# Will this change to a Trainium2 kernel pass its check?

The kernel runs 3 model parts in a row (swinl, fnetl, tinyllama) on the 8 cores of one Trainium2 chip. It is written with Tile and Bass and kept as a source tree under src/, which a build step joins into one file. The check builds it, runs it in the instruction-level simulator with the race detector on, and compares the outputs with a reference. The source before the change passes.

## The change

~~~diff
--- a/src/common/banks.py
+++ b/src/common/banks.py
@@ -7,7 +7,7 @@
         self.held = tc.tile_pool(name="banks", bufs=1, space=bass.MemoryType.PSUM)
         self.pool = self.held.__enter__()
         self.use(ALL_BANKS)
-        self.pairs = 0
+        self.pairs = 1
     def use(self, banks):
         self.ring, self.turn = list(banks), 0
     def _next(self):
--- a/src/swinl/load.py
+++ b/src/swinl/load.py
@@ -9,13 +9,13 @@
     width = src.shape[1]
     view = bass.AP(src, heads[0] * width + c.POS - 127 - P, [[1, 32], [width, len(heads)], [1, c.BIAS]])
     return [(tile, tile[0:32, :, :], view)]
-def spread_bias(net, i, on_act):
+def spread_bias(net, i, on_act, quarters):
     bias = net[f"s_bias{i}"]
-    for a in range(1, 4):
+    for a in quarters:
         copy = net.nc.scalar.copy if a in on_act else net.nc.vector.tensor_copy
         copy(bias[32 * a : 32 * a + 32, :, 0 : 3 * P], bias[0:32, :, 32 * a : 32 * a + 3 * P])
 def load_qkv(net):
-    return [load for w in (c.WK, c.WQ, c.WV) for load in w.loads(net)]
+    return [load for w in (c.WQ, c.WK, c.WV) for load in w.loads(net)]
 def load_wo(net):
     return c.WO.loads(net)
 def clear_rows(net):
--- a/src/swinl/qkv.py
+++ b/src/swinl/qkv.py
@@ -26,16 +26,16 @@
         for t in range(2):
             nc.tensor.transpose(bank[:, t, :], feature_cols(hn[:, t, :], k), net["ident"][:])
         gain_and_bias(net, hT[:, k], bank[:], "swinl_g_a", "swinl_b_a", k, k in (1, 3))
-def project_k(net, j, between):
+def project_k(net, j):
     nc, hT, kT, cols = net.nc, net["s_hT"], net.tile("s_kT"), slice(j * P, (j + 1) * P)
     bank = net.banks.f32(2, P)
     accumulate(nc, bank[:], [(c.WK.at(net, k, cols), hT[:, k]) for k in range(c.KD)])
-    between()
     nc.scalar.activation(kT[:, j], bank[:], ACT.Identity, bias=net.vec.col(net, "swinl_b_k", j))
-def project_q(net, j):
+def project_q(net, j, between=lambda: None):
     nc, hT, qT, cols = net.nc, net["s_hT"], net.tile("s_qT"), slice(j * P, (j + 1) * P)
     bank = net.banks.f32(2, P)
     accumulate(nc, bank[:], [(c.WQ.at(net, k, cols), hT[:, k]) for k in range(c.KD)])
+    between()
     for t, half in enumerate((net.peer, net.own)):
         nc.vector.tensor_scalar(qT[:, j, t, :], bank[:, ds(half, 1), :].rearrange("p a t -> p (a t)"),
                                 net.vec.col(net, "swinl_b_q", j), c.SCALE, ALU.add, ALU.mult)
--- a/src/swinl/run.py
+++ b/src/swinl/run.py
@@ -9,12 +9,12 @@
 def start(net, stream):
     first, early, late, _ = net.vec.groups
     qkv = s_load.load_qkv(net)
+    build_zeros(net)
     net.read_core([ENG.PE, ENG.DVE, ENG.Pool])
     stream.issue("first", s_load.load_x(net) + qkv[:1] + early.loads(net) + qkv[1:])
+    preload(net, ACT.Exp)
     stream.issue("bias", first.loads(net) + s_load.load_bias(net, 0) + s_load.load_bias(net, 1), queue=net.nc.scalar)
-    build_zeros(net)
     build_first(net)
-    preload(net, ACT.Exp)
     s_load.clear_rows(net)
     stream.issue("attention", s_load.load_wo(net) + s_load.load_rows(net) + late.loads(net))
     stream.issue("mlp", s_load.load_mlp(net))
@@ -26,13 +26,17 @@
     ex = net.ex
     _, early, late, last = net.vec.groups
     s_qkv.turn_in(net)
-    for j in range(3):
-        s_qkv.project_k(net, j, lambda: j or early.turn(net))
-    s_load.spread_bias(net, 0, ())
-    s_load.spread_bias(net, 1, (2, 3))
-    for j in range(2):
-        s_qkv.project_q(net, j)
+    s_qkv.project_q(net, 0, lambda: early.turn(net))
+    s_load.spread_bias(net, 0, (), range(1, 2))
+    s_qkv.project_q(net, 1)
+    s_load.spread_bias(net, 0, (), range(2, 4))
+    s_qkv.project_k(net, 0)
+    s_qkv.project_k(net, 1)
+    s_load.spread_bias(net, 1, (2, 3), range(2, 3))
+    s_qkv.project_k(net, 2)
+    s_load.spread_bias(net, 1, (2, 3), range(3, 4))
     s_qkv.project_v(net, 0)
+    s_load.spread_bias(net, 1, (2, 3), range(1, 2))
     net.banks.use(range(2))
     attend.soften(net, 0, 0)
     s_qkv.project_q(net, 2)
~~~

## Review

The diff sets Banks.pairs to 1, swaps WQ and WK loads, and reorders projections in src/swinl/run.py. Starting from the hunk in src/common/banks.py: which banks do f32, pair and other takers draw from, and what does the counter pairs decide?

~~~text
$ cat -n src/common/banks.py | sed -n '1,60p'
1	from concourse import bass
2	from src.common.base import BF, F32, P
3	BANK_BYTES = 2048
4	ALL_BANKS = range(8)
5	class Banks:
6	    def __init__(self, tc):
7	        self.held = tc.tile_pool(name="banks", bufs=1, space=bass.MemoryType.PSUM)
8	        self.pool = self.held.__enter__()
9	        self.use(ALL_BANKS)
10	        self.pairs = 0
11	    def use(self, banks):
12	        self.ring, self.turn = list(banks), 0
13	    def _next(self):
14	        bank = self.ring[self.turn % len(self.ring)]
15	        self.turn += 1
16	        return bank
17	    def _tile(self, shape, dtype, bank, name):
18	        return self.pool.tile([P, *shape], dtype, name=name, tag=name, offset=bank * BANK_BYTES)
19	    def f32(self, *shape):
20	        bank = self._next()
21	        return self._tile(shape, F32, bank, f"bank{bank}")
22	    def bf16(self, *shape):
23	        bank = self._next()
24	        return self._tile(shape, BF, bank, f"bank{bank}")
25	    def two(self, *shape):
26	        self.pairs += 1
27	        bank = 2 + 2 * (self.pairs % 3)
28	        return self._tile(shape, F32, bank, f"pair{bank}")
29	    def close(self):
30	        self.held.__exit__(None, None, None)
~~~

Lines 19-28 answer it: two() steps pairs and takes bank 2 + 2*(pairs % 3), so the first pair moves from bank 4 to bank 6; f32 and bf16 follow the ring. From the hunk in src/swinl/run.py: which bank allocations precede the first pair, and what order do start and the body impose?

~~~text
$ cat -n src/swinl/run.py | sed -n '1,80p'
1	from src.common.banks import ALL_BANKS
2	from src.common.base import ACT, ENG
3	from src.common.consts import build_first, build_rest, build_zeros
4	from src.common.filler import warm
5	from src.common.tables import preload
6	from src.fnetl import load as f_load
7	from src.swinl import attend, load as s_load, mlp as s_mlp, proj as s_proj, qkv as s_qkv
8	from src.tinyllama import config as t_config, load as t_load, mlp as t_mlp
9	def start(net, stream):
10	    first, early, late, _ = net.vec.groups
11	    qkv = s_load.load_qkv(net)
12	    net.read_core([ENG.PE, ENG.DVE, ENG.Pool])
13	    stream.issue("first", s_load.load_x(net) + qkv[:1] + early.loads(net) + qkv[1:])
14	    stream.issue("bias", first.loads(net) + s_load.load_bias(net, 0) + s_load.load_bias(net, 1), queue=net.nc.scalar)
15	    build_zeros(net)
16	    build_first(net)
17	    preload(net, ACT.Exp)
18	    s_load.clear_rows(net)
19	    stream.issue("attention", s_load.load_wo(net) + s_load.load_rows(net) + late.loads(net))
20	    stream.issue("mlp", s_load.load_mlp(net))
21	    warm(net, 11)
22	    s_qkv.norm_in(net, lambda: first.turn(net))
23	    build_rest(net)
24	    net.nc.gpsimd.memset(net.tile("t_got")[:], 0.0)
25	def swin(net, stream):
26	    ex = net.ex
27	    _, early, late, last = net.vec.groups
28	    s_qkv.turn_in(net)
29	    for j in range(3):
30	        s_qkv.project_k(net, j, lambda: j or early.turn(net))
31	    s_load.spread_bias(net, 0, ())
32	    s_load.spread_bias(net, 1, (2, 3))
33	    for j in range(2):
34	        s_qkv.project_q(net, j)
35	    s_qkv.project_v(net, 0)
36	    net.banks.use(range(2))
37	    attend.soften(net, 0, 0)
38	    s_qkv.project_q(net, 2)
39	    attend.soften(net, 0, 1)
40	    s_qkv.project_v(net, 1)
41	    attend.soften(net, 0, 2)
42	    mixes = f_load.load_mix(net)
43	    stream.issue("cos", f_load.load_rows(net) + last.loads(net) + mixes[:2])
44	    steps = [(t, g) for t in range(2) for g in range(4)]
45	    for i, (t, g) in enumerate(steps):
46	        turned = attend.turn(net, t, g)
47	        if i + 3 < len(steps):
48	            attend.soften(net, *steps[i + 3])
49	        if (t, g) == (1, 2):
50	            stream.issue("sin", mixes[2:] + f_load.load_mlp(net), gate=turned)
51	        warm(net, g < 2)
52	        if g == 3:
53	            attend.mix(net, t)
54	            if t == 0:
55	                s_proj.peer_tokens(net)
56	                ex.swap("att", net["s_att_in"][:], net["s_att"][:])
57	                s_proj.residual_in(net)
58	    net.banks.use(ALL_BANKS)
59	    preload(net, ACT.Gelu_apprx_tanh)
60	    stream.issue("gate", t_load.load_gate(net))
61	    late.turn(net)
62	    s_proj.own_tokens(net)
63	    warm(net, 9)
64	    s_proj.norm_mid(net)
65	    warm(net, 2)
66	    ex.swap("h2", net["s_h2_in"][:], net["s_h2T"][:])
67	    t_mlp.clear(net, t_config.BLOCKS[:1])
68	    stream.issue("down_0", t_load.load_down(net, t_config.BLOCKS[:1]))
69	    s_mlp.up(net, 1)
70	    s_mlp.own(net, 0)
71	    last.turn(net)
72	    net.nc.gpsimd.memset(net.tile("f_pq")[:], 0.0)
73	    s_mlp.up(net, 0)
74	    for n in range(2):
75	        s_mlp.partial(net, n)
76	        ex.swap(f"part{n}", net[f"s_part_in{n}"][:], net[f"s_part{n}"][:])
77	    s_mlp.finish(net, 0)
78	    s_mlp.own(net, 1)
79	    s_mlp.finish(net, 1)
80	def send_rows(net, quarters):
~~~

Line 30 turns early inside the first project_k, line 36 narrows the ring to banks 0 and 1, and attend.soften follows; pair takers were not shown here. From the early.turn call in the src/swinl/run.py hunk: what do project_v and the transposes read and which banks do they take?

~~~text
$ cat -n src/swinl/qkv.py | sed -n '1,62p'
1	from src.common.base import ACT, ALU, P, ds
2	from src.common.matmul import accumulate
3	from src.common.norms import finish_stats, row_apply, row_stats
4	from src.swinl import config as c
5	def feature_cols(x, k):
6	    return x[:, k :: c.KD]
7	def gain_and_bias(net, dst, src, gain, bias, k, on_act):
8	    gain, bias = net.vec.col(net, gain, k), net.vec.col(net, bias, k)
9	    if on_act:
10	        net.nc.scalar.activation(dst, src, ACT.Identity, bias=bias, scale=gain)
11	    else:
12	        net.nc.vector.tensor_scalar(dst, src, gain, bias, ALU.mult, ALU.add)
13	def norm_in(net, between):
14	    nc, x, hn = net.nc, net["s_x"], net.tile("s_hn")
15	    stats, mv = net.tile("s_stats"), net.tile("s_mv")
16	    for t in range(2):
17	        row_stats(nc, x[:, t, :], stats[:, 2 * t : 2 * t + 2, :])
18	        finish_stats(net, stats[:, 2 * t : 2 * t + 2, :], mv[:, 2 * t : 2 * t + 2], c.EPS)
19	    between()
20	    for t in range(2):
21	        row_apply(nc, hn[:, t, :], x[:, t, :], mv[:, 2 * t : 2 * t + 2])
22	def turn_in(net):
23	    nc, hn, hT = net.nc, net["s_hn"], net.tile("s_hT")
24	    for k in range(c.KD):
25	        bank = net.banks.bf16(2, P)
26	        for t in range(2):
27	            nc.tensor.transpose(bank[:, t, :], feature_cols(hn[:, t, :], k), net["ident"][:])
28	        gain_and_bias(net, hT[:, k], bank[:], "swinl_g_a", "swinl_b_a", k, k in (1, 3))
29	def project_k(net, j, between):
30	    nc, hT, kT, cols = net.nc, net["s_hT"], net.tile("s_kT"), slice(j * P, (j + 1) * P)
31	    bank = net.banks.f32(2, P)
32	    accumulate(nc, bank[:], [(c.WK.at(net, k, cols), hT[:, k]) for k in range(c.KD)])
33	    between()
34	    nc.scalar.activation(kT[:, j], bank[:], ACT.Identity, bias=net.vec.col(net, "swinl_b_k", j))
35	def project_q(net, j):
36	    nc, hT, qT, cols = net.nc, net["s_hT"], net.tile("s_qT"), slice(j * P, (j + 1) * P)
37	    bank = net.banks.f32(2, P)
38	    accumulate(nc, bank[:], [(c.WQ.at(net, k, cols), hT[:, k]) for k in range(c.KD)])
39	    for t, half in enumerate((net.peer, net.own)):
40	        nc.vector.tensor_scalar(qT[:, j, t, :], bank[:, ds(half, 1), :].rearrange("p a t -> p (a t)"),
41	                                net.vec.col(net, "swinl_b_q", j), c.SCALE, ALU.add, ALU.mult)
42	def project_v(net, t):
43	    nc, hT, v = net.nc, net["s_hT"], net.tile("s_v")
44	    nc.gpsimd.memset(v[:, t, :, c.HD : c.HD + 1], 1.0)
45	    bank = net.banks.f32(c.C)
46	    accumulate(nc, bank[:], [(hT[:, k, t], c.WV.at(net, k)) for k in range(c.KD)])
47	    nc.scalar.copy(v[:, t, :, 0 : c.HD], bank[:].rearrange("p (h e) -> p h e", e=c.HD))
~~~

The run file names net.vec.groups with first, early, late and last but not their members. From early.turn and net.vec in the diff: where do the classes behind vec, turn, spread_bias, two, s_bias, and WK or WQ sit across src/?

~~~text
$ grep -rnE 'banks\.two|spread_bias|s_bias|c\.W[QKV]\b|^W[QKVO]+ |read_core|def turn\(|def preload|\.col\(|build_zeros' src
src/swinl/config.py:19:    "swinl_pos_bias": ("hbm", None), "swinl_w_o": ("hbm", None),
src/swinl/config.py:25:WQ = Weight("s_wq", "swinl_w_q", KD, C, 6, major="row")
src/swinl/config.py:26:WK = Weight("s_wk", "swinl_w_k", KD, C, 6, major="row")
src/swinl/config.py:27:WV = Weight("s_wv", "swinl_w_v", KD, C, 6, major="row")
src/swinl/config.py:28:WO = Weight("s_wo", "swinl_w_o", KC, D, 3)
src/swinl/mlp.py:13:        return lambda bank: nc.scalar.activation(hid[:, n, :], bank[:], ACT.Gelu_apprx_tanh, bias=net.vec.col(net, "swinl_b_up", n))
src/swinl/plan.py:6:    for w in (c.WQ, c.WK, c.WV):
src/swinl/plan.py:12:        add(f"s_bias{i}", [P, len(heads), c.BIAS], BF, "s_load", "s_attn")
src/swinl/run.py:3:from src.common.consts import build_first, build_rest, build_zeros
src/swinl/run.py:12:    net.read_core([ENG.PE, ENG.DVE, ENG.Pool])
src/swinl/run.py:15:    build_zeros(net)
src/swinl/run.py:31:    s_load.spread_bias(net, 0, ())
src/swinl/run.py:32:    s_load.spread_bias(net, 1, (2, 3))
src/swinl/attend.py:15:        bias = net[f"s_bias{i}"][:, head - c.BIAS_HEADS[i][0], ds(half * P, 2 * P)]
src/swinl/attend.py:22:    two = net.banks.two(4, 2 * P)
src/swinl/attend.py:29:def turn(net, t, g):
src/swinl/load.py:8:    tile, src, heads = net.tile(f"s_bias{i}"), net.ins["swinl_pos_bias"], c.BIAS_HEADS[i]
src/swinl/load.py:12:def spread_bias(net, i, on_act):
src/swinl/load.py:13:    bias = net[f"s_bias{i}"]
src/swinl/load.py:18:    return [load for w in (c.WK, c.WQ, c.WV) for load in w.loads(net)]
src/swinl/qkv.py:8:    gain, bias = net.vec.col(net, gain, k), net.vec.col(net, bias, k)
src/swinl/qkv.py:32:    accumulate(nc, bank[:], [(c.WK.at(net, k, cols), hT[:, k]) for k in range(c.KD)])
src/swinl/qkv.py:34:    nc.scalar.activation(kT[:, j], bank[:], ACT.Identity, bias=net.vec.col(net, "swinl_b_k", j))
src/swinl/qkv.py:38:    accumulate(nc, bank[:], [(c.WQ.at(net, k, cols), hT[:, k]) for k in range(c.KD)])
src/swinl/qkv.py:41:                                net.vec.col(net, "swinl_b_q", j), c.SCALE, ALU.add, ALU.mult)
src/swinl/qkv.py:46:    accumulate(nc, bank[:], [(hT[:, k, t], c.WV.at(net, k)) for k in range(c.KD)])
src/common/tables.py:1:def preload(net, func):
src/common/consts.py:13:def build_zeros(net):
src/common/vectors.py:26:    def turn(self, net):
src/common/vectors.py:50:        return self.of[name].col(net, name, j)
src/common/exchange.py:19:    def turn(self, name, got, sent):
src/common/net.py:10:    def read_core(self, engines=None):
src/tinyllama/mlp.py:16:        gain = net.vec.col(net, "tinyllama_g_m", k)
src/fnetl/mlp.py:12:        out, bias = hid[:, j, :].rearrange("p (r t) -> p r t", r=8), net.vec.col(net, "fnetl_b_m0up", j)
src/fnetl/mlp.py:25:                             bias=net.vec.col(net, "fnetl_b_m0up", j))
src/fnetl/run.py:16:    net.read_core()
~~~

The grep places two() at src/swinl/attend.py:22 alone in src/, with bias tiles read at line 15. The file qkv.py takes one ring bank per turn_in chunk and per projection, so the bank a late projection holds depends on order. From line 22: who writes and reads the pair, and which bias does each soften touch?

~~~text
$ cat -n src/swinl/attend.py | sed -n '1,60p'
1	from src.common.base import ACT, ALU, AX, P, ds
2	from src.common.colnorm import widen
3	from src.common.filler import warm
4	from src.common.turns import transpose_blocks
5	from src.swinl import config as c
6	GROUPS = [[(0, 0), (1, 0), (0, 1), (1, 1)], [(0, 2), (1, 2), (0, 3), (1, 3)], [(2, 0), (2, 1)], [(2, 2), (2, 3)]]
7	PLACE = {4 * chunk + i: (g, s) for g, heads in enumerate(GROUPS) for s, (chunk, i) in enumerate(heads)}
8	def slots(g):
9	    return [(s, 4 * chunk + i, chunk, i) if len(GROUPS[g]) == 4 else (2 * s, 4 * chunk + i, chunk, i)
10	            for s, (chunk, i) in enumerate(GROUPS[g])]
11	def scores(net, t, g, out):
12	    nc, half = net.nc, net.own if t == 0 else net.peer
13	    for s, head, _, _ in slots(g):
14	        i = head // len(c.BIAS_HEADS[0])
15	        bias = net[f"s_bias{i}"][:, head - c.BIAS_HEADS[i][0], ds(half * P, 2 * P)]
16	        nc.tensor.matmul(out[:, s, :], net["flip"][:], bias, start=s % 2 == 0, stop=False, skip_group_check=True)
17	    for s, _, chunk, i in sorted(slots(g), key=lambda x: (x[2], x[3])):
18	        rows = slice(32 * i, 32 * i + 32)
19	        nc.tensor.matmul(out[:, s, :], net["s_qT"][rows, chunk, t], net["s_kT"][rows, chunk], start=False, stop=True, skip_group_check=True)
20	def soften(net, t, g):
21	    nc, nmax, p = net.nc, net.tile(f"s_nmax{t}"), net.tile(f"s_p{g}")
22	    two = net.banks.two(4, 2 * P)
23	    scores(net, t, g, two)
24	    each, (chunk, i) = len(GROUPS[g]) // 2, GROUPS[g][0]
25	    out = nmax[:].rearrange("p (ch i) -> p i ch", i=4)[:, i : i + 2, chunk : chunk + each]
26	    nc.vector.tensor_reduce(out, two[:].rearrange("p (b s) r -> p b s r", b=2)[:, :, :each], AX.X, ALU.max, negate=True)
27	    for j, (s, head, _, _) in enumerate(slots(g)):
28	        nc.scalar.activation(p[:, j].rearrange("p a b -> p (a b)"), two[:, s, :], ACT.Exp, bias=nmax[:, head : head + 1])
29	def turn(net, t, g):
30	    nc, p, pT, n = net.nc, net[f"s_p{g}"], net.tile(f"s_pT{g}"), 2 * len(GROUPS[g])
31	    bank = net.banks.bf16(n, P)
32	    transpose_blocks(nc, bank, [p[:, i // 2, i % 2, :] for i in range(n)], net["ident"])
33	    return (nc.scalar.copy if (t, g) == (0, 1) else nc.vector.tensor_copy)(pT[:].rearrange("p h r t -> p (h r) t"), bank[:])
34	def mix(net, t):
35	    nc, inv, m, out = net.nc, net.tile(f"s_sum{t}"), net.tile(f"s_mix{t}"), net.tile(f"s_mixT{t}")
36	    bank = net.banks.f32(c.HEADS, c.HD + 1)
37	    for head in range(c.HEADS):
38	        g, s = PLACE[head]
39	        for r in range(2):
40	            nc.tensor.matmul(bank[:, head, :], net[f"s_pT{g}"][:, s, r], net["s_v"][:, r, head, :], start=r == 0, stop=r == 1)
41	    warm(net, 3)
42	    nc.vector.reciprocal(inv[:], bank[:, :, c.HD])
43	    nc.vector.tensor_tensor(m[:].rearrange("p (h e) -> p h e", e=c.HD), bank[:, :, 0 : c.HD],
44	                            inv[:].unsqueeze(2).broadcast_to([P, c.HEADS, c.HD]), ALU.mult)
45	    bank = net.banks.bf16(c.KC, P)
46	    transpose_blocks(nc, bank, [m[:, j * P : (j + 1) * P] for j in range(c.KC)], net["ident"])
47	    warm(net, 2)
48	    nc.vector.tensor_tensor(out[:], bank[:], widen(net.vec.cols(net, "swinl_b_v"), P), ALU.add)
~~~

The same grep places Vectors.turn at src/common/vectors.py:26 and a col accessor at line 50. From the early.turn call that the diff moves into project_q: which bank does turn take, what does it write, and which names belong to early?

~~~text
$ cat -n src/common/vectors.py | sed -n '1,60p'
1	from src.common.base import BF, F32, P
2	class Vectors:
3	    def __init__(self, group, row=(), tile=()):
4	        self.group, self.row, self.tile, self.at, n = group, row, tile, {}, 0
5	        for name, length in [*tile, *row]:
6	            assert length % P == 0
7	            self.at[name] = (n, length // P)
8	            n += length // P
9	        self.turned = sum(length // P for _, length in tile)
10	        self.n = n
11	    def plan(self, plan, first, last):
12	        if self.tile:
13	            plan.add(self.group + "_raw", [P, P], BF, first, last)
14	        if self.row:
15	            plan.add(self.group + "_row", [P, self.n - self.turned], BF, first, last)
16	        plan.add(self.group + "_cols", [P, self.n], F32, first, last)
17	    def loads(self, net):
18	        out = []
19	        for name, _ in self.row:
20	            row, (r, k) = net.tile(self.group + "_row"), self.at[name]
21	            out.append((row, row[:, r - self.turned : r - self.turned + k], net.ins[name].rearrange("(p k) -> p k", p=P)))
22	        for name, _ in self.tile:
23	            raw, (r, k) = net.tile(self.group + "_raw"), self.at[name]
24	            out.append((raw, raw[r : r + k, :], net.ins[name].rearrange("(a b) -> a b", b=P)))
25	        return out
26	    def turn(self, net):
27	        nc, cols = net.nc, net.tile(self.group + "_cols")
28	        if self.row:
29	            nc.vector.tensor_copy(cols[:, self.turned :], net[self.group + "_row"][:, : self.n - self.turned])
30	        if self.turned:
31	            bank = net.banks.bf16(P)
32	            nc.tensor.transpose(bank[:, : self.turned], net[self.group + "_raw"][: self.turned, :],
33	                                net["ident"][: self.turned, : self.turned])
34	            nc.vector.tensor_copy(cols[:, : self.turned], bank[:, : self.turned])
35	    def col(self, net, name, j=0):
36	        r, k = self.at[name]
37	        assert j < k
38	        return net[self.group + "_cols"][:, r + j : r + j + 1]
39	    def cols(self, net, name):
40	        r, k = self.at[name]
41	        return net[self.group + "_cols"][:, r : r + k]
42	class VectorSet:
43	    def __init__(self, *groups):
44	        self.groups = groups
45	        self.of = {name: g for g in groups for name in g.at}
46	    def plan(self, plan, first, last):
47	        for g in self.groups:
48	            g.plan(plan, first, last)
49	    def col(self, net, name, j=0):
50	        return self.of[name].col(net, name, j)
51	    def cols(self, net, name):
52	        return self.of[name].cols(net, name)
~~~

attend.py:22 takes a two-bank pair that attend.py:13-19 fills on PE and attend.py:26-28 empties on DVE and ScalarE; vectors.py:26-34 takes one ring bank, but group names were not shown. From warm, preload and issue in run.py: which src/ lines take banks or place tiles?

~~~text
$ grep -rnE 'banks\.|def (tile|warm|issue|read_core|preload|build_\w+|loads|at|accumulate)\b|Vectors\(|VectorSet\(|"swinl_[bg]_(k|q|a)"|KD ?=|KD,|tile_pool' src
src/swinl/proj.py:9:    bank = net.banks.f32(c.HALF)
src/swinl/proj.py:42:        bank = net.banks.bf16(2, P)
src/swinl/config.py:5:KD = D // 128
src/swinl/config.py:18:    "swinl_b_q": ("hbm",), "swinl_b_k": ("hbm",), "swinl_b_v": ("hbm",),
src/swinl/config.py:22:FIRST = dict(row=[("swinl_g_a", D), ("swinl_b_a", D)])
src/swinl/config.py:23:EARLY = dict(tile=[("swinl_b_k", C), ("swinl_b_q", C), ("swinl_b_v", C)])
src/swinl/config.py:25:WQ = Weight("s_wq", "swinl_w_q", KD, C, 6, major="row")
src/swinl/config.py:26:WK = Weight("s_wk", "swinl_w_k", KD, C, 6, major="row")
src/swinl/config.py:27:WV = Weight("s_wv", "swinl_w_v", KD, C, 6, major="row")
src/swinl/config.py:29:WU = Weight("s_wu", "swinl_w_up", KD, H, 2, major="row")
src/swinl/mlp.py:18:    bank = net.banks.f32(c.HALF)
src/swinl/plan.py:18:    add("s_hT", [P, c.KD, 2, P], BF, "s_load", "s_qkv")
src/swinl/plan.py:33:    add("s_h2T", [P, c.KD, P], BF, "s_proj", "s_out")
src/swinl/plan.py:41:    plan.add("s_h2_in", [P, c.KD, P], BF, first, "s_up")
src/swinl/run.py:36:    net.banks.use(range(2))
src/swinl/run.py:58:    net.banks.use(ALL_BANKS)
src/swinl/attend.py:22:    two = net.banks.two(4, 2 * P)
src/swinl/attend.py:31:    bank = net.banks.bf16(n, P)
src/swinl/attend.py:36:    bank = net.banks.f32(c.HEADS, c.HD + 1)
src/swinl/attend.py:45:    bank = net.banks.bf16(c.KC, P)
src/swinl/qkv.py:25:        bank = net.banks.bf16(2, P)
src/swinl/qkv.py:28:        gain_and_bias(net, hT[:, k], bank[:], "swinl_g_a", "swinl_b_a", k, k in (1, 3))
src/swinl/qkv.py:31:    bank = net.banks.f32(2, P)
src/swinl/qkv.py:34:    nc.scalar.activation(kT[:, j], bank[:], ACT.Identity, bias=net.vec.col(net, "swinl_b_k", j))
src/swinl/qkv.py:37:    bank = net.banks.f32(2, P)
src/swinl/qkv.py:41:                                net.vec.col(net, "swinl_b_q", j), c.SCALE, ALU.add, ALU.mult)
src/swinl/qkv.py:45:    bank = net.banks.f32(c.C)
src/schedule.py:29:    vec = VectorSet(Vectors("vf", **s_config.FIRST), Vectors("va", **s_config.EARLY), Vectors("vb", **s_config.LATE), Vectors("vc", tile=f_config.VECTORS + t_config.VECTORS))
src/common/filler.py:5:def warm(net, n):
src/common/filler.py:7:        bank = net.banks.f32(COLS)
src/common/arena.py:32:        self.held = tc.tile_pool(name="arena", bufs=1)
src/common/arena.py:34:    def tile(self, name):
src/common/colnorm.py:10:    bank = net.banks.f32(t)
src/common/colnorm.py:16:    bank = net.banks.f32(1)
src/common/colnorm.py:23:    out = net.banks.f32(t)
src/common/banks.py:7:        self.held = tc.tile_pool(name="banks", bufs=1, space=bass.MemoryType.PSUM)
src/common/stream.py:7:    def issue(self, name, loads, gate=None, queue=None):
src/common/tables.py:1:def preload(net, func):
src/common/consts.py:13:def build_zeros(net):
src/common/consts.py:15:def build_first(net):
(82 lines in all)
~~~

The grep puts b_k, b_q and b_v in EARLY (config.py:23), called va at schedule.py:29, so the moved turn precedes each column read. From preload and build_zeros in the run.py hunk, and warm in run.py: what does src/common do in arena.py?

~~~text
$ grep -rnE 'memset|iota|affine|nc\.|net\.|self\.|return|^def|    def|for |if ' src/common/arena.py
5:    def __init__(self, stages):
6:        self.order = {s: i for i, s in enumerate(stages)}
7:        self.entries = {}
8:    def add(self, name, shape, dtype, born, dies, at=None):
9:        assert name not in self.entries, name
11:        self.entries[name] = dict(name=name, shape=shape, dtype=dtype, need=need,
12:                                  born=self.order[born], dies=self.order[dies], at=at)
13:    def place(self):
15:        todo = sorted(self.entries.values(), key=lambda e: (e["at"] is None, -(e["dies"] - e["born"]) * e["need"], e["name"]))
16:        for e in todo:
17:            busy = sorted((f["at"], f["at"] + f["need"]) for f in placed if f["born"] <= e["dies"] and e["born"] <= f["dies"])
18:            if e["at"] is None:
20:                for lo, hi in busy:
21:                    if at + e["need"] <= lo:
27:        return max(e["at"] + e["need"] for e in placed)
29:    def __init__(self, tc, plan):
30:        self.plan = plan
31:        self.top = plan.place()
32:        self.held = tc.tile_pool(name="arena", bufs=1)
33:        self.pool = self.held.__enter__()
34:    def tile(self, name):
35:        e = self.plan.entries[name]
36:        return self.pool.tile(list(e["shape"]), e["dtype"], name=name, tag=name, offset=e["at"])
37:    def close(self):
38:        self.held.__exit__(None, None, None)
~~~

Lines 13-36 answer for arena.py alone: stage lifetimes place tiles and the diff changes none; filler.py, tables.py, consts.py and stream.py were not shown. From the pool.tile calls with tag and offset in banks.py and arena.py: how does the library order tiles of different tags that share bytes?

~~~text
$ grep -rnE 'overlap|offset: |offset is not None|def tile_pool|def tile\(|def release|deadlock|def allocate' lib/concourse
(library or docs, not printed)
~~~

The grep showed no rule for shared bytes; it pointed to lib/concourse/tile_rust.pyi:111-174, where tile, its offset and release stand. The run.py hunk moves preload ahead of build_first: which tile does preload read, which builder makes it, and how does stream.issue queue its work?

~~~text
$ grep -rnE 'def (preload|build_zeros|build_first|issue|read_core|warm|__getitem__)|ENG\.|zero|net\.tile\(|nc\.(scalar|sync|gpsimd)|queue|dma|gate|banks\.f32\(COLS' src/common
src/common/filler.py:4:    plan.add("zeros", [P, COLS], BF, first, last)
src/common/filler.py:5:def warm(net, n):
src/common/filler.py:7:        bank = net.banks.f32(COLS)
src/common/filler.py:9:            net.nc.tensor.matmul(bank[:], net["zeros"][:, :P], net["zeros"][:], start=True, stop=True)
src/common/colnorm.py:20:    nc.gpsimd.tensor_tensor(small[:t, 1:2], small[:t, 0:1], net["minus_half"][:t, 0:1], ALU.pow)
src/common/colnorm.py:29:    nc.scalar.copy(zb, z)
src/common/colnorm.py:34:        nc.scalar.activation(sq[:, half], c[:, half], ACT.Square)
src/common/stream.py:7:    def issue(self, name, loads, gate=None, queue=None):
src/common/stream.py:8:        tc, queue = self.net.tc, queue or self.net.nc.sync
src/common/stream.py:16:                    queue.dma_start(dst, src).then_inc(sem, 16)
src/common/stream.py:18:            if gate is not None:
src/common/stream.py:19:                after(tc, section, gate, f"stream batch {name} is gated")
src/common/tables.py:1:def preload(net, func):
src/common/tables.py:2:    scratch = net.tile("act_scratch")
src/common/tables.py:3:    net.nc.scalar.activation(scratch[:, 0:1], net["zeros"][:, 0:1], func)
src/common/consts.py:13:def build_zeros(net):
src/common/consts.py:14:    net.nc.vector.memset(net.tile("zeros")[:], 0.0)
src/common/consts.py:15:def build_first(net):
src/common/consts.py:16:    net.nc.gpsimd.memset(net.tile("minus_half")[:], -0.5)
src/common/consts.py:17:    make_identity(net.nc, net.tile("ident")[:])
src/common/consts.py:19:    nc, flip = net.nc, net.tile("flip")
src/common/consts.py:20:    nc.gpsimd.memset(flip[:], 0.0)
src/common/consts.py:21:    nc.gpsimd.affine_select(out=flip[:], in_=flip[:], compare_op=ALU.not_equal, fill=1.0, base=1 - P,
src/common/consts.py:23:    nc.gpsimd.memset(net.tile("ones_row")[:], 1.0)
src/common/consts.py:24:    nc.gpsimd.memset(net.tile("mean_bf")[:], 1.0 / 1024)
src/common/consts.py:25:    make_identity(nc, net.tile("ident_f32")[:])
src/common/vectors.py:20:            row, (r, k) = net.tile(self.group + "_row"), self.at[name]
src/common/vectors.py:23:            raw, (r, k) = net.tile(self.group + "_raw"), self.at[name]
src/common/vectors.py:27:        nc, cols = net.nc, net.tile(self.group + "_cols")
src/common/weights.py:16:        net.nc.gpsimd.memset(net.tile(f"{self.name}.rest")[self.rest :, 0, :], 0.0)
src/common/weights.py:19:            tile = net.tile(f"{self.name}.rest")
src/common/weights.py:22:        tile = net.tile(f"{self.name}.{i}")
src/common/exchange.py:16:        return self.cc.remote_dma_broadcast_einops(every, mine, remote_sem=self.sem(name), repeat="R p f -> S p R f")
src/common/exchange.py:18:        return self.cc.remote_dma_broadcast_einops(every, mine, remote_sem=self.sem(name), repeat="R p f -> S (R p) f")
src/common/exchange.py:20:        return self.cc.remote_dma_broadcast_einops(got, sent, remote_sem=self.sem(name), rearrange="R P S F -> S P R F")
src/common/exchange.py:25:        for arm in self.net.tc.SwitchCoreId([ENG.Pool], n=128):
src/common/exchange.py:33:                self.cc.remote_dma(dst, src, remote_sem=self.sem(name), local_sem=self.sem("sent"), pid=peer.peer_pid,
src/common/exchange.py:34:                                   routing_id=peer.peer_routing_id, dma_engine_mask=peer.peer_dma_mask)
src/common/exchange.py:35:            gains[rank] = len(pieces) * peer.peer_dma_mask.bit_count()
src/common/exchange.py:47:        for arm in self.net.tc.SwitchCoreId([ENG.Pool], n=128):
(43 lines in all)
~~~

tables.py:2-3 reads zeros, which consts.py:13-14 fills on DVE, so preload follows its builder; stream.py:16 increments a semaphore by 16 per transfer, while read_core's body was not shown. From stream.issue in the run.py hunk: how does each batch count, and does any wait span loads whose order the swap changes?

~~~text
$ cat -n src/common/stream.py | sed -n '1,40p'
1	from src.common.order import after
2	RING = 16
3	class Stream:
4	    def __init__(self, net):
5	        self.net, self.turn = net, 0
6	        self.ring = [net.tc.alloc_semaphore(f"weights_{i}") for i in range(RING)]
7	    def issue(self, name, loads, gate=None, queue=None):
8	        tc, queue = self.net.tc, queue or self.net.nc.sync
9	        for lo in range(0, len(loads), RING):
10	            done = {}
11	            with tc.tile_critical(name=f"load_{name}_{lo}", done=done):
12	                section = tc.active_crit_inst
13	                for tile, dst, src in loads[lo : lo + RING]:
14	                    sem = self.ring[self.turn % RING]
15	                    self.turn += 1
16	                    queue.dma_start(dst, src).then_inc(sem, 16)
17	                    done[(sem, 16)] = [tile[:]]
18	            if gate is not None:
19	                after(tc, section, gate, f"stream batch {name} is gated")
~~~

stream.py:6-17 gives each load the next of 16 semaphores and a per-tile threshold of 16; the swap moves no total, but reuse rules were not shown. From the earlier library grep, which pointed to lib/concourse/tile_rust.pyi:111-174: what does a tile with an explicit offset wait for when a different tag held those bytes, and what releases it?

~~~text
$ cat -n lib/concourse/tile_rust.pyi | sed -n '104,183p'
(library or docs, not printed)
~~~

tile_rust.pyi:111-129 and 174 showed signatures only, so they did not show what shared bytes wait for. Still open are that PSUM rule, semaphore reuse in stream.py and read_core's body.

## Verdict

1. The change puts the WQ load before the WK load and projections Q0 and Q1 before those of K, interleaves spread_bias, hoists build_zeros and preload, and starts pairs at 1.
2. Vectors: EARLY (config.py:23) holds b_k and b_q. Its turn, formerly inside project_k(0), now lies inside project_q(0) before b_q is read, and K follows. Closed.
3. Preload: tables.py:3 reads zeros; consts.py:14 writes it on DVE, now earlier in the program. Closed for program order; read_core was not opened.
4. Bias: all six quarter copies still precede soften(0, 0), the first call whose matmuls read a bias tile (attend.py:15-16). Sources are rows 0:32, destinations start at row 32, so the copies do not depend on one another. Closed for values.
5. Banks: banks.py:26-27 gives first pair 2 + 2*(2 % 3) = 6, formerly 2 + 2*(1 % 3) = 4. Either way the pair shares bytes with ring banks under another tag. Six projections and the early turn still take seven ring banks before banks.use(range(2)); none of those banks needs a later pair to be emptied. attend.py:16 starts each half of the pair afresh. The library's wait for shared bytes was not seen: open, likely by address.
6. Loads: stream.py:14-17 draws 16 semaphores in turn. Apart from tile name and source, WQ and WK have equal arguments (config.py:25-26), so they likely trade positions without moving other loads. Reuse rules were not read: open.
7. The greatest risk is step 5; it likely comes out ordered, so the kernel likely passes.

Forecast: passes.

## The check

~~~text
tile_stack_swinl_fnetl_tinyllama.py: 40 modules, 1284 lines
Relative error of output 0 in the simulator: 4.279e-03
Relative error of output 1 in the simulator: 5.220e-03
Relative error of output 2 in the simulator: 6.718e-03
1 passed
~~~

## What the pass rests on

The kernel passed, so the output agrees with the forecast, though the bank-sharing wait remains unread. qkv.py:37-41 keeps the Q bank live while the moved early.turn takes another ring bank (vectors.py:31), which makes bank choice a candidate. What do the docs say of a slot whose earlier tile still has a use ahead?

~~~text
$ grep -rnE 'tile slot|[Rr]elease|same tag|explicit offset|offset=|slot wait|last use' docs
(library or docs, not printed)
~~~

The grep showed in docs/trainium-docs/programming-models/02-tile.md that tiles with offsets may overlap and that Tile adds waits, with the rule itself at lines 48-66. From that pointer: what happens when the new tile takes bytes of an earlier tile that later instructions still read?

~~~text
$ cat -n docs/trainium-docs/programming-models/02-tile.md | sed -n '44,68p'
(library or docs, not printed)
~~~

02-tile.md:48-62 answers: for tiles placed by offset=, the first write to a tile waits for the last use of the tiles written before it on those bytes, and an instruction that reads one and writes another there stops the compile. That closes pair sharing. Does the change rest on early.turn taking a bank other than Q0's live one?

The changed project_q(0) calls early.turn while the bank of Q0 awaits its two DVE reads, so safety rests on the ring giving the turn another bank. With both on bank 1, the transpose at vectors.py:32 must wait for the last read of Q0's bank at qkv.py. Those reads need b_q from va_cols, which the copy at vectors.py:34 fills from that transpose. The waits form a cycle, so Tile's scheduler should stop the build with a deadlock.

~~~diff
--- a/src/swinl/run.py
+++ b/src/swinl/run.py
@@ -26,7 +26,9 @@
     ex = net.ex
     _, early, late, last = net.vec.groups
     s_qkv.turn_in(net)
+    net.banks.use([1])
     s_qkv.project_q(net, 0, lambda: early.turn(net))
+    net.banks.use(ALL_BANKS)
     s_load.spread_bias(net, 0, (), range(1, 2))
     s_qkv.project_q(net, 1)
     s_load.spread_bias(net, 0, (), range(2, 4))
~~~

The build should stop with a Tile scheduler deadlock on tile slots: the early vectors' transpose would wait for the release of bank1, while Q0's reads of bank1 would wait for the columns that this transpose supplies.

~~~text
tile_stack_swinl_fnetl_tinyllama.py: 40 modules, 1286 lines
E   concourse.bass_interp.DeadlockException: Deadlock detected!
E   Tile f_wu.0_748 (needed by I-4365, InstRemoteWaitInc from src/common/stream.py:11) is waiting for a slot of tag 'f_wu.0' (without tag= or offset=, a tile's tag is its name) of pool 'arena' (bufs=1); live tiles on the bytes of that tag's free slots: s_wq.0_102, s_wv.0_104.
E   Tile bank1_294 (needed by I-295, InstMatmult from src/common/vectors.py:32) is waiting for a slot of tag 'bank1' (without tag= or offset=, a tile's tag is its name) of pool 'banks' (bufs=1); all of that tag's slots are held by bank1_286.
E   If the tiles on a line above must be live at the same time, raise bufs= for their tag or give some of them another tag.
E   If tiles on the same bytes must be live at the same time, give one of them other bytes, for example with offset= or a larger ring window.
Core 0 deadlocked waiting for tile slot f_wu.0_748 (space=SB, bytes=1048576, tag=Some("f_wu.0_arena_97")) in I-4365
Core 0 deadlocked waiting for tile slot bank1_294 (space=PSUM, bytes=262144, tag=Some("bank1_banks_100")) in I-295
(cores stuck: [0]; every core's waits and its program are in check.log)
1 failed
~~~

## Why

In the changed src/swinl/run.py, project_q(0) takes a bank, and early.turn takes the next one before the DVE reads in src/swinl/qkv.py empty the first. With all eight banks in the ring of src/common/banks.py these two differ, so the transpose at src/common/vectors.py:32 does not wait for those reads, which need b_q from va_cols. With the ring cut to bank 1, Tile's scheduler stopped the build: bank1_294, needed by that transpose, waited for the slot held by bank1_286. No run isolates the new pair start, the load order, the earlier zeros and preload, the projection order, or the bias order. In these runs, the build failed when the early turn shared the bank of the projection waiting for its columns, and the kernel passed when the two took different banks.

Read before the verdict: src/common/banks.py:1-60, src/swinl/run.py:1-80, src/swinl/qkv.py:1-62, src/swinl/attend.py:1-60, src/common/vectors.py:1-60, src/common/stream.py:1-40, lib/concourse/tile_rust.pyi:104-183.
